# Will this change to a Trainium2 kernel pass its check?

The kernel runs 3 model parts in a row (bertl, mixerl, mpt1b) on the 8 cores of one Trainium2 chip. It is written with Tile and Bass and kept as a source tree under src/, which a build step joins into one file. The check builds it, runs it in the instruction-level simulator with the race detector on, and compares the outputs with a reference. The source before the change passes.

## The change

~~~diff
--- a/src/bertl/attention.py
+++ b/src/bertl/attention.py
@@ -1,55 +1,49 @@
+from itertools import chain
 from src.bertl import inproj, probs, scores
 from src.common.order import run, weave
 from src.common.section import Section
-def _uses(k, s, names, pairs):
-    names = names + [n for n in sorted(k.used, key=str) if isinstance(n, str)]
-    pairs = sorted({*pairs, *(n for n in k.used if not isinstance(n, str))})
-    k.used.clear()
-    for line in (s.pe, s.act, s.dve, s.pool):
-        if line.n:
-            s.ends(line.last(), *(k.a[n] for n in names), *(k.a.pairs[i] for i in pairs))
-def columns_early(k):
+def columns(k):
     nc, a, s = k.nc, k.a, k.s
     out = a.bank(7)[:, :22]
     s.dve.wait(s.pe.mark(nc.tensor.matmul(out, lhsT=a["vecs0"][:], rhs=a["ident"][:22, :22], start=True, stop=True)))
     k.free[7] = s.dve.mark(nc.vector.tensor_copy(out=a["cols0"][:], in_=out))
     s.act.wait(k.free[7])
-QK = ["q0", "q1", "kk", "k0", "k1"]
-def head0(k):
-    with Section(k, "head0") as s:
-        for j in range(3):
-            inproj.flip_tile(k, j)
-        columns_early(k)
-        run(inproj.queries_keys(k, 0, 0))
-        for j in range(3, 5):
-            inproj.flip_tile(k, j)
-        run(inproj.queries_keys(k, 0, 320))
-        _uses(k, s, [f"x{j}" for j in range(5)] + ["xT0", "ident", "wq", "wk", "cols0", "vecs0", "q0", "kk"], range(4))
-def head1(k):
-    with Section(k, "head1") as s:
-        scores.split(k, 0)
-        other = scores.both(k, 0, ((0, 4), (4, 1)))
-        for j in range(5, 8):
-            inproj.flip_tile(k, j, dve=False)
-            run(other, 2)
-        weave(inproj.queries_keys(k, 1, 0), other, 2)
-        for j in range(8, 10):
-            inproj.flip_tile(k, j, dve=False)
-            run(other, 2)
-        weave(inproj.queries_keys(k, 1, 320), other, 2)
-        scores.split(k, 1)
-        run(other)
-        other = scores.both(k, 1, ((0, 1), (1, 4)))
-        for b in range(2):
-            weave(inproj.values(k, b), other, 2)
-        run(other)
-        names = [f"x{j}" for j in range(5, 10)] + ["xT0", "xT1", "ident", "wq", "wk", "wv", "cols0", "v", "bv", "nm", "part"]
-        _uses(k, s, names + QK, range(4))
-def mix(k, chunk):
-    if k.mixing is None:
-        k.mixing = probs.pipeline(k)
-    with Section(k, f"mix{chunk}") as s:
-        while next(k.mixing) < chunk:
+    s.dve.wait(k.free[7])
+def project(k):
+    flips = lambda tiles, dve: chain(*(inproj.flip_tile(k, j, dve) for j in tiles))
+    run(flips(range(3), True))
+    columns(k)
+    run(inproj.queries_keys(k, 0, 0, dve=True))
+    run(flips((3, 4), True))
+    run(inproj.queries_keys(k, 0, 320, dve=True))
+    other = scores.both(k, 0, ((0, 4), (4, 1)))
+    weave(flips((5, 6, 7), False), other)
+    weave(inproj.queries_keys(k, 1, 0), other)
+    weave(flips((8, 9), False), other)
+    run(other)
+    scores.rows(k)
+    last = inproj.queries_keys(k, 1, 320)
+    run(last, 3)
+    scores.rows(k)
+    run(last)
+    other = scores.both(k, 1, ((0, 1), (1, 4)))
+    weave(inproj.values(k, 0), other)
+    scores.rows(k)
+    weave(inproj.values(k, 1), other, 2)
+    run(other)
+    scores.rows(k)
+def attention(k):
+    a = k.a
+    with Section(k, "attention") as s:
+        project(k)
+        steps = probs.pipeline(k)
+        while next(steps) < 2:
             pass
-        _uses(k, s, [], [])
+        s.ends(s.dve.last(), a["mixA"])
+        run(steps)
+        names = [f"x{j}" for j in range(10)] + [f"p{i}" for i in range(4)]
+        names += ["xT0", "xT1", "ident", "wq", "wk", "wv", "vecs0", "cols0", "q0", "q1", "k0", "k1", "v", "bv", "nm", "part", "ls", "rec"]
+        for line in (s.pe, s.act, s.dve):
+            s.ends(line.last(), *(a[n] for n in names), *a.pairs)
+        s.ends(s.dve.last(), a["mixB"])
 
--- a/src/bertl/inproj.py
+++ b/src/bertl/inproj.py
@@ -21,21 +21,35 @@
             s.act.wait(full)
             k.free[i] = s.act.mark(nc.scalar.copy(out=dst, in_=src))
         k.xt_ready[j].append(k.free[i])
+        yield
 def turn(k):
     k.turns += 1
     return 4 + k.turns % 2
-def queries_keys(k, b, c0):
+def queries_keys(k, b, c0, dve=False):
     nc, a, s = k.nc, k.a, k.s
-    for w, bias, out in (("wq", "b_q", "q0"), ("wk", "b_k", "kk")):
+    cols = slice(b * 640 + c0, b * 640 + c0 + 320)
+    for w, bias, out in (("wq", "b_q", "q"), ("wk", "b_k", "k")):
         i = turn(k)
         bank = a.bank(i)[:, :320]
         s.pe.wait(k.free[i], *(m for j in range(5 if c0 else 3) for m in k.xt_ready[5 * b + j]))
         for n in range(8):
             mm = nc.tensor.matmul(bank, lhsT=a[w][:, n, :], rhs=a[f"xT{b}"][:, n, c0 : c0 + 320], start=n == 0, stop=n == 7)
-        s.act.wait(s.pe.mark(mm))
-        col = a["cols0"][:, COL[bias] : COL[bias] + 1]
-        k.free[i] = s.act.mark(nc.scalar.activation(out=a[out][:, b * 640 + c0 : b * 640 + c0 + 320], in_=bank, func=ACT.Identity, bias=col))
-        k.qk_ready[b] = k.free[i]
+            if n in (2, 5):
+                yield
+        full = s.pe.mark(mm)
+        for h in range(2):
+            hp = slice(64 * h, 64 * h + 64)
+            col = a["cols0"][hp, COL[bias] : COL[bias] + 1]
+            line = s.dve if h and dve else s.act
+            line.wait(full)
+            if h and dve:
+                inst = nc.vector.tensor_scalar(out=a[out + "1"][hp, cols], in0=bank[hp], scalar1=col, scalar2=None, op0=ALU.add)
+            else:
+                inst = nc.scalar.activation(out=a[f"{out}{h}"][hp, cols], in_=bank[hp], func=ACT.Identity, bias=col)
+            k.qk_ready[b, h] = line.mark(inst)
+        if dve:
+            s.pe.wait(k.qk_ready[b, 0])
+        k.free[i] = k.qk_ready[b, 1]
         yield
 def values(k, b):
     nc, a, s = k.nc, k.a, k.s
--- a/src/bertl/plan.py
+++ b/src/bertl/plan.py
@@ -26,9 +26,8 @@
     "wv": (154112, (128, 8, 128), BF, 0, 0),
     "q0": (156160, (128, 1280), BF, 0, 1),
     "q1": (158720, (128, 1280), BF, 0, 1),
-    "kk": (161280, (128, 1280), BF, 0, 1),
-    "k0": (163840, (128, 1280), BF, 0, 1),
-    "k1": (166400, (128, 1280), BF, 0, 1),
+    "k0": (161280, (128, 1280), BF, 0, 1),
+    "k1": (163840, (128, 1280), BF, 0, 1),
     "v": (168960, (128, 10, 256), BF, 0, 1),
     "nm": (174080, (128, 10, 128), BF, 0, 1),
     "mixA": (176640, (128, 8, 96), BF, 0, 1),
--- a/src/bertl/probs.py
+++ b/src/bertl/probs.py
@@ -15,7 +15,6 @@
     s.act.wait(s.pe.mark(mm), k.p_free[slot])
     e = s.act.mark(nc.scalar.activation(out=a[f"p{slot}"][:, :, :w], in_=a.pairs[i][:, :, :w], func=ACT.Exp, scale=0.125))
     k.free[2 * i] = k.free[2 * i + 1] = e
-    k.used |= {f"p{slot}", i, "q0", "q1", "k0", "k1"}
     return e, slot
 def add(k, c, r, e, slot):
     nc, a, s = k.nc, k.a, k.s
@@ -26,17 +25,21 @@
         lhsT = a["v"][:, 5 * b + r, 128 * h : 128 * h + 128]
         mm = nc.tensor.matmul(a.bank(bank + h)[:, :w], lhsT=lhsT, rhs=a[f"p{slot}"][:, h, :w], start=r == 0, stop=r == 4)
     k.p_free[slot] = k.summed = s.pe.mark(mm)
-    k.used |= {f"p{slot}", bank // 2, "v"}
 def divide(k, c):
     nc, a, s = k.nc, k.a, k.s
     _, _, n, group, m0, _ = CHUNKS[c]
     w, bank = n * 128, 4 + 2 * (c % 2)
-    b0, b1, ls, rec = a.bank(bank)[:, :w], a.bank(bank + 1)[:, :w], a["ls"][:64, :w], a["rec"][:, :w]
+    b0, b1, ls, rec = a.bank(bank)[:, :w], a.bank(bank + 1)[:, :w], a["ls"][:, :w], a["rec"][:, :w]
     s.act.wait(k.summed, k.rec_free)
-    s.act.wait(s.act.mark(nc.scalar.activation(out=ls, in_=b0[64:128], func=ACT.Ln)))
-    e = s.act.mark(nc.scalar.activation(out=rec[0:64], in_=ls, func=ACT.Exp, scale=-1.0))
+    m = s.act.mark(nc.scalar.activation(out=ls[0:64], in_=b0[64:128], func=ACT.Ln))
     s.dve.wait(k.summed, k.rec_free)
-    m = s.dve.mark(nc.vector.reciprocal(out=rec[64:128], in_=b1[0:64]))
+    if c < 2:
+        s.act.wait(m)
+        e = s.act.mark(nc.scalar.activation(out=rec[0:64], in_=ls[0:64], func=ACT.Exp, scale=-1.0))
+        m = s.dve.mark(nc.vector.reciprocal(out=rec[64:128], in_=b1[0:64]))
+    else:
+        s.act.wait(s.act.mark(nc.scalar.activation(out=ls[64:128], in_=b1[0:64], func=ACT.Ln)))
+        m = e = s.act.mark(nc.scalar.activation(out=rec, in_=ls, func=ACT.Exp, scale=-1.0))
     view = "p (j s q) -> p j s q"
     out = a["mix" + group][:].rearrange("p s (j q) -> p j s q", q=16)[:, m0 : m0 + n]
     for h, src, wait in ((1, b1, m), (0, b0, e)):
@@ -44,7 +47,6 @@
         s.dve.wait(wait)
         i0, i1 = (x[hp].rearrange(view, s=8, q=16) for x in (src, rec))
         k.free[bank + h] = k.rec_free = s.dve.mark(nc.vector.tensor_tensor(out=out[hp], in0=i0, in1=i1, op=ALU.mult))
-    k.used |= {bank // 2, "ls", "rec", "mix" + group}
 def pipeline(k):
     steps = [(c, r) for c in range(len(CHUNKS)) for r in range(5)]
     made, due, done = [], {}, -1
--- a/src/bertl/scores.py
+++ b/src/bertl/scores.py
@@ -1,22 +1,17 @@
+from src.bertl.inproj import turn
 from src.common.ctx import ALU, AX
-def split(k, b):
-    a, g, s = k.a, k.nc.gpsimd, k.s
-    c = slice(b * 640, (b + 1) * 640)
-    s.pool.wait(k.qk_ready[b])
-    for out, src in ((a["k0"][0:64, c], a["kk"][0:64, c]), (a["k1"][64:128, c], a["kk"][64:128, c]), (a["q1"][:, c], a["q0"][:, c])):
-        k.split_ready[b] = s.pool.mark(g.tensor_copy(out=out, in_=src))
-        s.pool.wait(k.split_ready[b])
 def maxima(k, b, i0, n):
-    nc, a = k.nc, k.a
+    nc, a, s = k.nc, k.a, k.s
     tiles = slice(5 * b + i0, 5 * b + i0 + n)
     keys = b * 640
     for i in range(n + 1):
         for h in range(2):
-            s, hp, bank = k.s, slice(64 * h, 64 * h + 64), a.bank(6 + h)
-            s.pe.wait(k.free[6 + h], k.qk_ready[b])
+            bank = a.bank(6 + h)
+            s.pe.wait(k.free[6 + h], k.qk_ready[b, h])
             for t in range(n) if i == n else (i,):
-                lhsT = a["q0"][hp, (5 * b + i0 + t) * 128 : (5 * b + i0 + t + 1) * 128]
-                out, rhs = (bank, a["kk"][hp, keys : keys + 512]) if i < n else (bank[:, t * 128 : (t + 1) * 128], a["kk"][hp, keys + 512 : keys + 640])
+                lhsT = a[f"q{h}"][:, (5 * b + i0 + t) * 128 : (5 * b + i0 + t + 1) * 128]
+                kh = a[f"k{h}"]
+                out, rhs = (bank, kh[:, keys : keys + 512]) if i < n else (bank[:, t * 128 : (t + 1) * 128], kh[:, keys + 512 : keys + 640])
                 mm = nc.tensor.matmul(out, lhsT=lhsT, rhs=rhs, start=True, stop=True)
             s.dve.wait(s.pe.mark(mm))
             if i < n:
@@ -25,19 +20,21 @@
                 out, src = a["part"][:, tiles, 1 - h, 1], bank[:, : n * 128].rearrange("p (t r) -> p t r", t=n)
             k.free[6 + h] = s.dve.mark(nc.vector.tensor_reduce(out=out, in_=src, axis=AX.X, op=ALU.max))
             yield
-    s = k.s
     s.dve.wait(k.free[6], k.free[7])
     dst = a["nm"][:, tiles, :].rearrange("p t (h z) -> p t h z", h=2)[:, :, :, 0]
     neg = s.dve.mark(nc.vector.tensor_reduce(out=dst, in_=a["part"][:, tiles], axis=AX.X, op=ALU.max, negate=True))
-    s.pe.wait(neg)
+    k.rows_due.append((b, i0, n, neg))
+def rows(k):
+    nc, a, s = k.nc, k.a, k.s
+    b, i0, n, neg = k.rows_due.pop(0)
+    i = turn(k)
+    s.pe.wait(k.free[i], neg)
     for t in range(n):
-        mm = nc.tensor.matmul(a.bank(6)[:, t * 128 : (t + 1) * 128], lhsT=a["nm"][:, 5 * b + i0 + t, :], rhs=a["ident"][:], start=True, stop=True)
-    s.act.wait(s.pe.mark(mm), k.split_ready[b])
+        mm = nc.tensor.matmul(a.bank(i)[:, t * 128 : (t + 1) * 128], lhsT=a["nm"][:, 5 * b + i0 + t, :], rhs=a["ident"][:], start=True, stop=True)
+    s.act.wait(s.pe.mark(mm))
     cols = slice((5 * b + i0) * 128, (5 * b + i0 + n) * 128)
-    nc.scalar.copy(out=a["q0"][64:65, cols], in_=a.bank(6)[64:65, : n * 128])
-    k.free[6] = s.act.mark(nc.scalar.copy(out=a["q1"][0:1, cols], in_=a.bank(6)[0:1, : n * 128]))
-    k.row_ready[b] = k.free[6]
-    yield
+    nc.scalar.copy(out=a["q0"][64:65, cols], in_=a.bank(i)[64:65, : n * 128])
+    k.free[i] = k.row_ready[b] = s.act.mark(nc.scalar.copy(out=a["q1"][0:1, cols], in_=a.bank(i)[0:1, : n * 128]))
 def both(k, b, parts):
     for i0, n in parts:
         yield from maxima(k, b, i0, n)
--- a/src/common/consts.py
+++ b/src/common/consts.py
@@ -8,8 +8,12 @@
         i = s.pool.mark(nc.gpsimd.affine_select(
             out=a["ident"][:], in_=a["ident"][:], compare_op=ALU.not_equal, fill=1.0, base=0, pattern=[[-1, 128]], channel_multiplier=1,
         ))
-        k0, k1 = a["k0"], a["k1"]
-        for ap, value in ((a["nm"][:], 0.0), (a["v"][:], 1.0), (k0[64:128], 0.0), (k1[0:64], 0.0), (k0[64:65], 1.0), (k1[0:1], 1.0)):
+        q0, q1, k0, k1 = (a[n] for n in ("q0", "q1", "k0", "k1"))
+        s.pool.wait(i)
+        for ap, value in (
+            (q0[64:128], 0.0), (q1[0:64], 0.0), (k0[64:128], 0.0), (k1[0:64], 0.0), (k0[64:65], 1.0), (k1[0:1], 1.0),
+            (a["nm"][:], 0.0), (a["v"][:], 1.0),
+        ):
             zeros = s.pool.mark(nc.gpsimd.memset(ap, value))
             s.pool.wait(zeros)
         nc.vector.memset(a["ones"][:], 1.0)
@@ -23,7 +27,7 @@
             for j in range(tiles):
                 m = s.dve.mark(nc.vector.tensor_copy(out=a[name][:, j, 16 * j : 16 * j + 16], in_=a["s16"][:]))
         s.ends(m, *(a[n] for n in ("ident", "ones", "s16", "selA", "selB")))
-        s.ends(zeros, *(a[n] for n in ("nm", "v", "k0", "k1")))
+        s.ends(zeros, q0, q1, k0, k1, a["nm"], a["v"])
 def columns(k, vecs, cols, bank):
     nc, a = k.nc, k.a
     at = a[vecs].shape[0]
--- a/src/common/ctx.py
+++ b/src/common/ctx.py
@@ -12,7 +12,6 @@
         self.free = [None] * 8
         self.turns = self.pair_turn = self.p_turn = self.unit = 0
         self.p_free = [None] * 4
-        self.used = set()
-        self.xt_ready, self.qk_ready, self.v_ready, self.split_ready, self.row_ready = {}, {}, {}, {}, {}
-        self.mixing = self.summed = self.rec_free = None
+        self.xt_ready, self.qk_ready, self.v_ready, self.row_ready, self.rows_due = {}, {}, {}, {}, []
+        self.summed = self.rec_free = None
 
--- a/src/schedule.py
+++ b/src/schedule.py
@@ -1,4 +1,5 @@
-from src.bertl import attention, rows
+from src.bertl import rows
+from src.bertl.attention import attention
 from src.bertl import config as bertl
 from src.bertl import loads as bertl_loads
 from src.bertl import plan as bertl_plan
@@ -51,13 +52,10 @@
 def first_link(k):
     a = k.a
     with Link(k, "attention", 4, [a[n][:] for n in ("recvA", "recvB", "allxA0", "allxA1")]) as link:
-        attention.head0(k)
-        attention.head1(k)
         rows.residual(k)
         rows.biases(k)
-        attention.mix(k, 2)
+        attention(k)
         link.scatter(a["recvA"][:], a["mixA"][:], "R p S t -> S p R t")
-        attention.mix(k, 3)
         k.nc.scalar.preload_act_table_set("gelu_apprx_tanh_and_others")
         link.scatter(a["recvB"][:], a["mixB"][:], "R p S t -> S p R t")
         rows.out_proj(k, "A")
~~~

## Review

How does Section in src/common/section.py order engines, and what do ends, mark, wait and last do?

~~~text
$ cat -n src/common/section.py | sed -n '1,45p'
1	class Line:
2	    def __init__(self, section, eng, sem):
3	        self.section, self.eng, self.sem, self.n, self.seen = section, eng, sem, 0, {}
4	    def mark(self, inst):
5	        inst.then_inc(self.sem, 1)
6	        self.n += 1
7	        return self, self.n
8	    def wait(self, *marks):
9	        for m in marks:
10	            if m is not None and m[0].section is self.section and self.seen.get(m[0], 0) < m[1]:
11	                self.eng.wait_ge(m[0].sem, m[1])
12	                self.seen[m[0]] = m[1]
13	    def last(self):
14	        return (self, self.n) if self.n else None
15	class Sems:
16	    def __init__(self, tc):
17	        names = ("pe", "act", "dve", "pool")
18	        self.sets = [{n: tc.alloc_semaphore(f"{n}_{i}") for n in names} for i in range(3)]
19	        self.turn = 0
20	    def take(self):
21	        self.turn += 1
22	        return self.sets[self.turn % len(self.sets)]
23	class Section:
24	    def __init__(self, k, name):
25	        self.k, self.name = k, name
26	    def __enter__(self):
27	        nc, sems = self.k.nc, self.k.sems.take()
28	        self.pe = Line(self, nc.tensor, sems["pe"])
29	        self.act = Line(self, nc.scalar, sems["act"])
30	        self.dve = Line(self, nc.vector, sems["dve"])
31	        self.pool = Line(self, nc.gpsimd, sems["pool"])
32	        self.done = {}
33	        self.k.s = self
34	        self.guard = self.k.tc.tile_critical(name=self.name, done=self.done)
35	        self.guard.__enter__()
36	        return self
37	    def ends(self, mark, *tensors):
38	        if mark[0].section is self:
39	            self.done.setdefault((mark[0].sem, mark[1]), []).extend(t[:] for t in tensors)
40	    def __exit__(self, *exc):
41	        if exc[0] is None:
42	            for line in (self.pe, self.act, self.dve, self.pool):
43	                if line.n:
44	                    self.done.setdefault((line.sem, line.n), [])
45	        return self.guard.__exit__(*exc)
~~~

Which tiles in src/bertl/plan.py share byte ranges with q0, k0, k1, p0 to p3, ls, rec and the mix tiles, and what are the shapes of ls and rec?

~~~text
$ cat -n src/bertl/plan.py | sed -n '1,61p'
1	from src.common.ctx import BF, F32
2	PLAN = {
3	    "part": (4384, (128, 10, 2, 2), F32, 0, 1),
4	    "bv": (4544, (128, 128), BF, 0, 0),
5	    "wo": (34816, (128, 8, 1024), BF, 0, 1),
6	    "hi": (34816, (96, 1024), BF, 2, 3),
7	    "lo": (36864, (96, 1024), BF, 2, 3),
8	    "hidB": (38912, (128, 4, 4, 128), BF, 3, 4),
9	    "wu": (51200, (128, 8, 512), BF, 0, 3),
10	    "wd": (59392, (128, 4, 1024), BF, 0, 4),
11	    "recvA": (86016, (128, 8, 96), BF, 0, 1),
12	    "recvB": (87552, (128, 8, 64), BF, 0, 1),
13	    "y0B": (86016, (64, 1024), BF, 4, 4),
14	    "allxA0": (88576, (128, 8, 8, 48), BF, 0, 2),
15	    "allxA1": (94720, (128, 8, 8, 48), BF, 0, 2),
16	    "allxB": (100864, (128, 8, 8, 64), BF, 1, 3),
17	    "xT0": (129536, (128, 8, 640), BF, 0, 0),
18	    "xT1": (139776, (128, 8, 640), BF, 0, 0),
19	    "s": (133632, (128, 1024), F32, 1, 2),
20	    "t": (137728, (128, 1024), F32, 1, 4),
21	    "s2": (141824, (128, 1024), F32, 1, 4),
22	    "x1TA": (145920, (128, 2, 8, 48), BF, 1, 1),
23	    "t2": (145920, (128, 1024), F32, 2, 4),
24	    "wq": (150016, (128, 8, 128), BF, 0, 0),
25	    "wk": (152064, (128, 8, 128), BF, 0, 0),
26	    "wv": (154112, (128, 8, 128), BF, 0, 0),
27	    "q0": (156160, (128, 1280), BF, 0, 1),
28	    "q1": (158720, (128, 1280), BF, 0, 1),
29	    "kk": (161280, (128, 1280), BF, 0, 1),
30	    "k0": (163840, (128, 1280), BF, 0, 1),
31	    "k1": (166400, (128, 1280), BF, 0, 1),
32	    "v": (168960, (128, 10, 256), BF, 0, 1),
33	    "nm": (174080, (128, 10, 128), BF, 0, 1),
34	    "mixA": (176640, (128, 8, 96), BF, 0, 1),
35	    "mixB": (178176, (128, 8, 64), BF, 0, 1),
36	    "xbA": (183808, (96, 1024), F32, 0, 1),
37	    "xbB": (187904, (64, 1024), F32, 0, 1),
38	    "xoA": (192000, (96, 1024), BF, 0, 0),
39	    "xoB": (194048, (64, 1024), BF, 0, 0),
40	    "nrmB": (192000, (64, 1024), BF, 1, 2),
41	    "nrmA": (196096, (96, 1024), BF, 1, 1),
42	    "r_bab": (198144, (96, 1024), F32, 0, 2),
43	    "x1TB": (202240, (128, 8, 64), BF, 2, 2),
44	    "hidA0": (203264, (128, 4, 3, 128), BF, 2, 2),
45	    "hidA1": (206336, (128, 4, 3, 128), BF, 2, 2),
46	    "y0A": (209408, (96, 1024), BF, 2, 4),
47	}
48	for _i, _n in enumerate(("bo", "ga", "ba", "gm", "bm", "bd")):
49	    PLAN["r_" + _n] = (67584 + 2048 * _i, (96, 1024), BF, 0, 4 if _n in ("gm", "bm") else 2)
50	for _i in range(4):
51	    PLAN[f"p{_i}"] = (109056 + 2048 * _i, (128, 2, 512), BF, 1, 1)
52	PLAN["ls"] = (117248, (128, 512), F32, 1, 1)
53	PLAN["rec"] = (119296, (128, 512), F32, 1, 1)
54	for _j in range(10):
55	    PLAN[f"x{_j}"] = (109056 + 2048 * _j, (128, 1024), BF, 0, 0)
56	for _j in range(6):
57	    PLAN[f"part{_j}"] = (109056 + 2048 * _j, (128, 1024), BF, 2, 3)
58	    PLAN[f"rp{_j}"] = (121344 + 2048 * _j, (128, 1024), BF, 1, 3)
59	for _j in range(4):
60	    PLAN[f"part{6 + _j}"] = (43008 + 2048 * _j, (128, 1024), BF, 3, 4)
61	    PLAN[f"rp{6 + _j}"] = (100864 + 2048 * _j, (128, 1024), BF, 4, 4)
~~~

Section waits use wait_ge on marks of the same section; three semaphore sets rotate. Plan puts p0 to p3, ls and rec over x0 to x5. What barriers does probs.py place before those tiles are written, and after which step does it yield 2?

~~~text
$ cat -n src/bertl/probs.py | sed -n '1,62p'
1	from src.common.ctx import ACT, ALU
2	LAG = 2
3	CHUNKS = ((0, 0, 3, "A", 0, 2), (0, 3, 2, "A", 3, 1), (1, 0, 1, "A", 5, 0), (1, 1, 4, "B", 0, 0))
4	def score(k, c, r):
5	    nc, a, s = k.nc, k.a, k.s
6	    b, t0, n = CHUNKS[c][:3]
7	    w = n * 128
8	    cols = slice((5 * b + t0) * 128, (5 * b + t0 + n) * 128)
9	    keys = slice((5 * b + r) * 128, (5 * b + r + 1) * 128)
10	    i = k.pair_turn = (k.pair_turn + 1) % 2
11	    slot = k.p_turn = (k.p_turn + 1) % 4
12	    s.pe.wait(k.free[2 * i], k.row_ready[b])
13	    for h in range(2):
14	        mm = nc.tensor.matmul(a.pairs[i][:, h, :w], lhsT=a[f"k{h}"][:, keys], rhs=a[f"q{h}"][:, cols], start=True, stop=True)
15	    s.act.wait(s.pe.mark(mm), k.p_free[slot])
16	    e = s.act.mark(nc.scalar.activation(out=a[f"p{slot}"][:, :, :w], in_=a.pairs[i][:, :, :w], func=ACT.Exp, scale=0.125))
17	    k.free[2 * i] = k.free[2 * i + 1] = e
18	    k.used |= {f"p{slot}", i, "q0", "q1", "k0", "k1"}
19	    return e, slot
20	def add(k, c, r, e, slot):
21	    nc, a, s = k.nc, k.a, k.s
22	    b, _, n = CHUNKS[c][:3]
23	    w, bank = n * 128, 4 + 2 * (c % 2)
24	    s.pe.wait(e, k.free[bank], k.free[bank + 1], k.v_ready[b])
25	    for h in range(2):
26	        lhsT = a["v"][:, 5 * b + r, 128 * h : 128 * h + 128]
27	        mm = nc.tensor.matmul(a.bank(bank + h)[:, :w], lhsT=lhsT, rhs=a[f"p{slot}"][:, h, :w], start=r == 0, stop=r == 4)
28	    k.p_free[slot] = k.summed = s.pe.mark(mm)
29	    k.used |= {f"p{slot}", bank // 2, "v"}
30	def divide(k, c):
31	    nc, a, s = k.nc, k.a, k.s
32	    _, _, n, group, m0, _ = CHUNKS[c]
33	    w, bank = n * 128, 4 + 2 * (c % 2)
34	    b0, b1, ls, rec = a.bank(bank)[:, :w], a.bank(bank + 1)[:, :w], a["ls"][:64, :w], a["rec"][:, :w]
35	    s.act.wait(k.summed, k.rec_free)
36	    s.act.wait(s.act.mark(nc.scalar.activation(out=ls, in_=b0[64:128], func=ACT.Ln)))
37	    e = s.act.mark(nc.scalar.activation(out=rec[0:64], in_=ls, func=ACT.Exp, scale=-1.0))
38	    s.dve.wait(k.summed, k.rec_free)
39	    m = s.dve.mark(nc.vector.reciprocal(out=rec[64:128], in_=b1[0:64]))
40	    view = "p (j s q) -> p j s q"
41	    out = a["mix" + group][:].rearrange("p s (j q) -> p j s q", q=16)[:, m0 : m0 + n]
42	    for h, src, wait in ((1, b1, m), (0, b0, e)):
43	        hp = slice(64 * h, 64 * h + 64)
44	        s.dve.wait(wait)
45	        i0, i1 = (x[hp].rearrange(view, s=8, q=16) for x in (src, rec))
46	        k.free[bank + h] = k.rec_free = s.dve.mark(nc.vector.tensor_tensor(out=out[hp], in0=i0, in1=i1, op=ALU.mult))
47	    k.used |= {bank // 2, "ls", "rec", "mix" + group}
48	def pipeline(k):
49	    steps = [(c, r) for c in range(len(CHUNKS)) for r in range(5)]
50	    made, due, done = [], {}, -1
51	    for i in range(len(steps) + LAG):
52	        if i < len(steps):
53	            made.append(score(k, *steps[i]))
54	        if i >= LAG:
55	            c, r = steps[i - LAG]
56	            add(k, c, r, *made[i - LAG])
57	            if r == 4:
58	                due[i + CHUNKS[c][5]] = c
59	        if i in due:
60	            done = due[i]
61	            divide(k, done)
62	        yield done
~~~

What do flip_tile and values wait on and how many times do they yield, before the change?

~~~text
$ cat -n src/bertl/inproj.py | sed -n '1,58p'
1	from src.bertl.config import COL
2	from src.common.ctx import ACT, ALU
3	def flip_tile(k, j, dve=True):
4	    nc, a, s = k.nc, k.a, k.s
5	    x, out = a[f"x{j}"], a[f"xT{j // 5}"]
6	    c = slice(j % 5 * 128, (j % 5 + 1) * 128)
7	    k.xt_ready[j] = []
8	    for half in range(2):
9	        i = 2 * (j % 2) + half
10	        bank = a.bank(i)
11	        s.pe.wait(k.free[i])
12	        for n in range(4):
13	            f = 4 * half + n
14	            mm = nc.tensor.matmul(bank[:, n * 128 : (n + 1) * 128], lhsT=x[:, f::8], rhs=a["ident"][:], start=True, stop=True)
15	        full = s.pe.mark(mm)
16	        src, dst = bank.rearrange("p (n t) -> p n t", n=4), out[:, 4 * half : 4 * half + 4, c]
17	        if half and dve:
18	            s.dve.wait(full)
19	            k.free[i] = s.dve.mark(nc.vector.tensor_copy(out=dst, in_=src))
20	        else:
21	            s.act.wait(full)
22	            k.free[i] = s.act.mark(nc.scalar.copy(out=dst, in_=src))
23	        k.xt_ready[j].append(k.free[i])
24	def turn(k):
25	    k.turns += 1
26	    return 4 + k.turns % 2
27	def queries_keys(k, b, c0):
28	    nc, a, s = k.nc, k.a, k.s
29	    for w, bias, out in (("wq", "b_q", "q0"), ("wk", "b_k", "kk")):
30	        i = turn(k)
31	        bank = a.bank(i)[:, :320]
32	        s.pe.wait(k.free[i], *(m for j in range(5 if c0 else 3) for m in k.xt_ready[5 * b + j]))
33	        for n in range(8):
34	            mm = nc.tensor.matmul(bank, lhsT=a[w][:, n, :], rhs=a[f"xT{b}"][:, n, c0 : c0 + 320], start=n == 0, stop=n == 7)
35	        s.act.wait(s.pe.mark(mm))
36	        col = a["cols0"][:, COL[bias] : COL[bias] + 1]
37	        k.free[i] = s.act.mark(nc.scalar.activation(out=a[out][:, b * 640 + c0 : b * 640 + c0 + 320], in_=bank, func=ACT.Identity, bias=col))
38	        k.qk_ready[b] = k.free[i]
39	        yield
40	def values(k, b):
41	    nc, a, s = k.nc, k.a, k.s
42	    for t0, n in ((0, 4), (4, 1)):
43	        i = turn(k)
44	        bank = a.bank(i)
45	        s.pe.wait(k.free[i], *(m for j in range(5) for m in k.xt_ready[5 * b + j]))
46	        for t in range(n):
47	            for f in range(8):
48	                lhsT = a[f"xT{b}"][:, f, (t0 + t) * 128 : (t0 + t + 1) * 128]
49	                mm = nc.tensor.matmul(bank[:, t * 128 : (t + 1) * 128], lhsT=lhsT, rhs=a["wv"][:, f, :], start=f == 0, stop=f == 7)
50	            if t < n - 1:
51	                yield
52	        s.dve.wait(s.pe.mark(mm))
53	        src = bank[:, : n * 128].rearrange("p (t h e) -> p t h e", t=n, h=2)
54	        bias = a["bv"][:].rearrange("p (h e) -> p h e", h=2).unsqueeze(1).broadcast_to([128, n, 2, 64])
55	        dst = a["v"][:, 5 * b + t0 : 5 * b + t0 + n, :].rearrange("p t (x e) -> p t x e", x=4)[:, :, 0:4:3, :]
56	        k.free[i] = s.dve.mark(nc.vector.tensor_tensor(out=dst, in0=src, in1=bias, op=ALU.add))
57	        k.v_ready[b] = k.free[i]
58	        yield
~~~

The change pops k.rows_due outside the generators, so the number of steps matters. How do run and weave in src/common/order.py advance their generators?

~~~text
$ cat -n src/common/order.py | sed -n '1,10p'
1	_END = object()
2	def run(steps, n=None):
3	    while n is None or n > 0:
4	        if next(steps, _END) is _END:
5	            return
6	        if n is not None:
7	            n -= 1
8	def weave(steps, other, ratio=1):
9	    while next(steps, _END) is not _END:
10	        run(other, ratio)
~~~

Section enters tc.tile_critical with a done map. Where in lib/concourse is tile_critical defined?

~~~text
$ grep -rnE 'tile_critical|done_sem|def wait_critical|critical.*done' lib/concourse
(library or docs, not printed)
~~~

The lines read answer the step counts: values yields 5 steps, so 5 steps of scores.both reach the first append for batch 1. The grep placed tile_critical at tile_rust.pyi line 849. What contract does it state for done, semaphore reuse and mid-section marks?

~~~text
$ cat -n lib/concourse/tile_rust.pyi | sed -n '835,914p'
(library or docs, not printed)
~~~

The Pool memsets of q0 and q1 are new. What does src/common/consts.py order around ident, nm, v and its end marks?

~~~text
$ cat -n src/common/consts.py | sed -n '1,35p'
1	from src.common.ctx import ALU, AX
2	from src.common.section import Section
3	def matrices(k):
4	    nc, a = k.nc, k.a
5	    with Section(k, "matrices") as s:
6	        z = s.pool.mark(nc.gpsimd.memset(a["ident"][:], 0.0))
7	        s.pool.wait(z)
8	        i = s.pool.mark(nc.gpsimd.affine_select(
9	            out=a["ident"][:], in_=a["ident"][:], compare_op=ALU.not_equal, fill=1.0, base=0, pattern=[[-1, 128]], channel_multiplier=1,
10	        ))
11	        k0, k1 = a["k0"], a["k1"]
12	        for ap, value in ((a["nm"][:], 0.0), (a["v"][:], 1.0), (k0[64:128], 0.0), (k1[0:64], 0.0), (k0[64:65], 1.0), (k1[0:1], 1.0)):
13	            zeros = s.pool.mark(nc.gpsimd.memset(ap, value))
14	            s.pool.wait(zeros)
15	        nc.vector.memset(a["ones"][:], 1.0)
16	        nc.vector.memset(a["selA"][:], 0.0)
17	        z2 = s.dve.mark(nc.vector.memset(a["selB"][:], 0.0))
18	        s.dve.wait(i)
19	        with nc.allow_low_precision("sums of one 1.0"):
20	            r = s.dve.mark(nc.vector.tensor_reduce(out=a["s16"][:], in_=a["ident"][:].rearrange("p (r q) -> p q r", q=16), axis=AX.X, op=ALU.add))
21	        s.dve.wait(r, z2)
22	        for name, tiles in (("selA", 6), ("selB", 4)):
23	            for j in range(tiles):
24	                m = s.dve.mark(nc.vector.tensor_copy(out=a[name][:, j, 16 * j : 16 * j + 16], in_=a["s16"][:]))
25	        s.ends(m, *(a[n] for n in ("ident", "ones", "s16", "selA", "selB")))
26	        s.ends(zeros, *(a[n] for n in ("nm", "v", "k0", "k1")))
27	def columns(k, vecs, cols, bank):
28	    nc, a = k.nc, k.a
29	    at = a[vecs].shape[0]
30	    with Section(k, "columns") as s:
31	        out = a.bank(bank)[:, :at]
32	        m = s.pe.mark(nc.tensor.matmul(out, lhsT=a[vecs][:], rhs=a["ident"][:at, :at], start=True, stop=True))
33	        s.dve.wait(m)
34	        m = s.dve.mark(nc.vector.tensor_copy(out=a[cols][:], in_=out))
35	        s.ends(m, a[vecs], a[cols], a["ident"], a.pairs[bank // 2])
~~~

The consts lines show ident awaited by DVE and nm, v, k0 and k1 filled under Pool marks; the diff adds the memsets of q0 and q1 to that loop. The contract of a critical section may also be written in the documentation. Where do the pages in docs/ speak of tile_critical, done and overlapping tensors?

~~~text
$ grep -rnE 'tile_critical|done=' docs
(library or docs, not printed)
~~~

The docs grep pointed to 02-tile.md lines 118 to 160. What must done cover, and what does a critical body wait for at entry?

~~~text
$ cat -n docs/trainium-docs/programming-models/02-tile.md | sed -n '114,172p'
(library or docs, not printed)
~~~

The docs lines leave it to the kernel to order the body's instructions among themselves. No hazard that was followed fires on the lines read. Does the check agree with a pass?

## Verdict

1. The change merges four sections into one, writes q0/q1/k0/k1 directly and drops kk and Pool's split. Among themselves, the body's instructions rely on its marks.
2. p0-p3, ls and rec lie on x0-x5. Each writer first waits for a PE mark (probs.py 15, 35, 38) issued after PE's flips, so those reads are finished. This, the weightiest risk, is closed.
3. Score pairs: PE waits for row_ready, an ACT mark behind the last flips; DVE copies of tiles 3 and 4 were awaited at queries_keys(k, 0, 320).
4. The ACT/DVE halves of a query/key bank: PE waits for both. maxima waits for qk_ready[b, h]. DVE waits for its own cols0 copy.
5. Zeroed rows of q0/q1 are ended by consts; k0 row 64 meets q0 row 64 at zero until rows writes it, after that group's maxima.
6. rows_due: values yields 5 times; maxima(0,1) yields 4, so the fifth step appends before the pop.
7. divide: the joint Exp follows both Ln marks; DVE waits for it, and rec_free guards reuse.
8. done lists the body's tensors; mixA's mark follows chunk 2.
9. k0/k1 at 161280 and 163840 take exactly the bytes that kk and k0 had.

Forecast: passes.

## The check

~~~text
tile_stack_bertl_mixerl_mpt1b.py: 32 modules, 1148 lines
Relative error of output 0 in the simulator: 3.112e-03
Relative error of output 1 in the simulator: 4.528e-03
Relative error of output 2 in the simulator: 5.285e-03
1 passed
~~~

## What the pass rests on

The check answers that the kernel passes, with relative errors of 3.112e-03, 4.528e-03 and 5.285e-03. Since rows is now apart from maxima, where does PE wait for DVE's last write of nm?

~~~text
$ cat -n src/bertl/scores.py | sed -n '1,43p'
1	from src.bertl.inproj import turn
2	from src.common.ctx import ALU, AX
3	def maxima(k, b, i0, n):
4	    nc, a, s = k.nc, k.a, k.s
5	    tiles = slice(5 * b + i0, 5 * b + i0 + n)
6	    keys = b * 640
7	    for i in range(n + 1):
8	        for h in range(2):
9	            bank = a.bank(6 + h)
10	            s.pe.wait(k.free[6 + h], k.qk_ready[b, h])
11	            for t in range(n) if i == n else (i,):
12	                lhsT = a[f"q{h}"][:, (5 * b + i0 + t) * 128 : (5 * b + i0 + t + 1) * 128]
13	                kh = a[f"k{h}"]
14	                out, rhs = (bank, kh[:, keys : keys + 512]) if i < n else (bank[:, t * 128 : (t + 1) * 128], kh[:, keys + 512 : keys + 640])
15	                mm = nc.tensor.matmul(out, lhsT=lhsT, rhs=rhs, start=True, stop=True)
16	            s.dve.wait(s.pe.mark(mm))
17	            if i < n:
18	                out, src = a["part"][:, 5 * b + i0 + i, 1 - h, 0:1], bank
19	            else:
20	                out, src = a["part"][:, tiles, 1 - h, 1], bank[:, : n * 128].rearrange("p (t r) -> p t r", t=n)
21	            k.free[6 + h] = s.dve.mark(nc.vector.tensor_reduce(out=out, in_=src, axis=AX.X, op=ALU.max))
22	            yield
23	    s.dve.wait(k.free[6], k.free[7])
24	    dst = a["nm"][:, tiles, :].rearrange("p t (h z) -> p t h z", h=2)[:, :, :, 0]
25	    neg = s.dve.mark(nc.vector.tensor_reduce(out=dst, in_=a["part"][:, tiles], axis=AX.X, op=ALU.max, negate=True))
26	    k.rows_due.append((b, i0, n, neg))
27	def rows(k):
28	    nc, a, s = k.nc, k.a, k.s
29	    b, i0, n, neg = k.rows_due.pop(0)
30	    i = turn(k)
31	    s.pe.wait(k.free[i], neg)
32	    for t in range(n):
33	        mm = nc.tensor.matmul(a.bank(i)[:, t * 128 : (t + 1) * 128], lhsT=a["nm"][:, 5 * b + i0 + t, :], rhs=a["ident"][:], start=True, stop=True)
34	    s.act.wait(s.pe.mark(mm))
35	    cols = slice((5 * b + i0) * 128, (5 * b + i0 + n) * 128)
36	    nc.scalar.copy(out=a["q0"][64:65, cols], in_=a.bank(i)[64:65, : n * 128])
37	    k.free[i] = k.row_ready[b] = s.act.mark(nc.scalar.copy(out=a["q1"][0:1, cols], in_=a.bank(i)[0:1, : n * 128]))
38	def both(k, b, parts):
39	    for i0, n in parts:
40	        yield from maxima(k, b, i0, n)
~~~

The lines show that rows line 31 waits for neg, the mark of DVE's write of nm at line 25. Without neg, which report does the run give?

In scores.py DVE writes the negated maxima into nm at line 25, and PE reads nm as lhsT at line 33 in the separate function rows. The neg mark at line 31 is the direct order between them. For group (0, 4, 1), PE's other waits after that write name ACT marks or older DVE marks; for group (1, 1, 4) rows follows the last maxima at once. Without neg, PE can read nm while DVE is still writing it, so the race detector should report a data race on nm between DVE and PE.

~~~diff
--- a/src/bertl/scores.py
+++ b/src/bertl/scores.py
@@ -28,7 +28,7 @@
     nc, a, s = k.nc, k.a, k.s
     b, i0, n, neg = k.rows_due.pop(0)
     i = turn(k)
-    s.pe.wait(k.free[i], neg)
+    s.pe.wait(k.free[i])
     for t in range(n):
         mm = nc.tensor.matmul(a.bank(i)[:, t * 128 : (t + 1) * 128], lhsT=a["nm"][:, 5 * b + i0 + t, :], rhs=a["ident"][:], start=True, stop=True)
     s.act.wait(s.pe.mark(mm))
~~~

The build should succeed, and the simulator should stop with a RaceCondition on nm between DVE's tensor_reduce at scores.py line 25 and PE's matmul at line 33. This should be a data race, not a deadlock.

~~~text
tile_stack_bertl_mixerl_mpt1b.py: 32 modules, 1148 lines
E   concourse.bass_interp.WorkerRaceCondition: Worker process crashed during simulation: 1 (exit code 1), 2 (exit code 1), 3 (exit code 1), 4 (exit code 1), 5 (exit code 1), 6 (exit code 1), 7 (exit code 1), 8 (exit code 1)
E   Worker 1 raised bass_rust.RaceCondition: Single-core race (core 0)
E   READ(timed_kernel/nm_189) without proper synchronization with prior op WRITE(timed_kernel/nm_189) which is DVE instruction #40, but this READ is only synchronized with DVE instructions through #37.
E   Prior Instruction I-703 : DVE TensorReduce wait:S[dve_2]>=25 out=[dt.bfloat16@timed_kernel/nm_189_set+512:[[1280, 128], [64, 2]]] in=[dt.float32@timed_kernel/part_562_set+16:[[40, 128], [2, 2], [1, 2]]] op=AluOpType.max axis=AxisListType.X negate=True  update:S[dve_2]++1 layer=timed_kernel
E   Current Instruction I-735 :  PE Matmult wait:S[act_2]>=24 out=[dt.float32@pair2_set+512:[[1024, 128], [1, 128]]] in=[dt.bfloat16@timed_kernel/ident_178_set:[[128, 128], [1, 128]], dt.bfloat16@timed_kernel/nm_189_set+512:[[1280, 128], [1, 128]]] start_tensor_calc=True stop_tensor_calc=True tile_size=(128, 128) tile_position=(0, 0)  update:S[pe_2]++1 layer=timed_kernel
E   Prior WRITE AP: PhysicalAccessPattern(ap=[[1280, 128], [64, 2]], offset=512, dtype=dt.bfloat16, dynamic_ap_info=None, memref='timed_kernel/nm_189', memsetref='timed_kernel/nm_189_set', shape_register=None, bass_ap=None)
E   Current READ AP: PhysicalAccessPattern(ap=[[1280, 128], [1, 128]], offset=512, dtype=dt.bfloat16, dynamic_ap_info=None, memref='timed_kernel/nm_189', memsetref='timed_kernel/nm_189_set', shape_register=None, bass_ap=None)
E   Shadow view of prior WRITE:315
E   Shadow view of current READ:342
E   Prior Instruction Traceback:
E     File "test_sim_stack_bertl_mixerl_mpt1b.py", line 1161, in test_tile_stack_bertl_mixerl_mpt1b
E       _rtest()
E     File "test_sim_stack_bertl_mixerl_mpt1b.py", line 867, in test_tile_stack_bertl_mixerl_mpt1b
E       _ret = tile_stack_bertl_mixerl_mpt1b_kernel(tc, ins, outs)
E     File "src/main.py:6, in tile_stack_bertl_mixerl_mpt1b_kernel
E       schedule__run(tc, ins, outs)
E     File "src/schedule.py:37, in schedule__run
E       schedule__first_link(k)
E     File "src/schedule.py:57, in schedule__first_link
E       bertl_attention__attention(k)
E     File "src/bertl/attention.py:38, in bertl_attention__attention
E       bertl_attention__project(k)
E     File "src/bertl/attention.py:22, in bertl_attention__project
E       common_order__weave(flips((8, 9), False), other)
E     File "src/common/order.py:10, in common_order__weave
E       common_order__run(other, ratio)
E     File "src/common/order.py:4, in common_order__run
E       if next(steps, common_order___END) is common_order___END:
E     File "src/bertl/scores.py:40, in bertl_scores__both
E       yield from bertl_scores__maxima(k, b, i0, n)
E     File "src/bertl/scores.py:25, in bertl_scores__maxima
E       neg = s.dve.mark(nc.vector.tensor_reduce(out=dst, in_=a["part"][:, tiles], axis=common_ctx__AX.X, op=common_ctx__ALU.max, negate=True))
E   Current Instruction Traceback:
E     File "test_sim_stack_bertl_mixerl_mpt1b.py", line 1161, in test_tile_stack_bertl_mixerl_mpt1b
E       _rtest()
E     File "test_sim_stack_bertl_mixerl_mpt1b.py", line 867, in test_tile_stack_bertl_mixerl_mpt1b
E       _ret = tile_stack_bertl_mixerl_mpt1b_kernel(tc, ins, outs)
E     File "src/main.py:6, in tile_stack_bertl_mixerl_mpt1b_kernel
E       schedule__run(tc, ins, outs)
E     File "src/schedule.py:37, in schedule__run
...
E     File "src/bertl/scores.py:33, in bertl_scores__rows
E       mm = nc.tensor.matmul(a.bank(i)[:, t * 128 : (t + 1) * 128], lhsT=a["nm"][:, 5 * b + i0 + t, :], rhs=a["ident"][:], start=True, stop=True)
E   caused by RuntimeError: in instruction I-735: OpDebugInfo(OpDebugInfoData { op_name: None, tensorizer_id: None, filename: Some("tile_stack_bertl_mixerl_mpt1b.py"), lineno: Some(255), bass_funcname: Some("bertl_scores__rows"), kernel_name: Some("test_tile_stack_bertl_mixerl_mpt1b:timed_kernel"), 
E   (The other workers' errors are in this exception's `raised`, and on stderr.)
1 failed
~~~

## Why

In src/bertl/scores.py the change moves the matmuls on nm out of maxima into rows and hands DVE's mark neg across in k.rows_due. At line 31 PE waits for neg before it reads nm at line 33, and the changed kernel passed. With neg alone taken from that wait, the run ended in a RaceCondition: PE's read at nm offset 512, tile index 4, was synchronized with DVE only through instruction #37, while the write at line 25 was #40. That bears out this one wait; the runs do not isolate the other orders of the change. In these runs, PE's reads of nm held where PE had waited for the mark of DVE's write of the maxima into the tiles read, and one read raced where PE's waits covered only earlier DVE instructions.

Read before the verdict: src/common/section.py:1-45, src/bertl/plan.py:1-61, src/bertl/probs.py:1-62, src/bertl/inproj.py:1-58, src/common/order.py:1-10, lib/concourse/tile_rust.pyi:835-914, src/common/consts.py:1-35, docs/trainium-docs/programming-models/02-tile.md:114-172.
